# Will this change to a Trainium2 kernel pass its check?

The kernel runs 3 model parts in a row (ast, sdxl, stablelm) on the 8 cores of one Trainium2 chip. It is written with Tile and Bass and kept as a source tree under src/, which a build step joins into one file. The check builds it, runs it in the instruction-level simulator with the race detector on, and compares the outputs with a reference. The source before the change passes.

## The change

~~~diff
--- a/src/ast/attention.py
+++ b/src/ast/attention.py
@@ -6,7 +6,7 @@
     mem, w = env.mem, {n: env.ins["ast_w_" + n][i] for n in ("q", "k", "v", "o", "up", "down")}
     own, weights = selfattention.load(env, SPLIT, KT, w["q"], w["k"], w["v"]), {}
     hT = mem.tile("hT", [P, 2, KT, HALF], BF16)
-    norm.to_features(env, x, D, stats, EPS, lambda: cols["g_a"], lambda: cols["b_a"], hT[:].rearrange("p a k t -> p k a t"), busy=8 if i else 4)
+    norm.to_features(env, x, D, stats, EPS, lambda: cols["g_a"], lambda: cols["b_a"], hT[:].rearrange("p a k t -> p k a t"), busy=9 if i else 4)
     bias.ready()
     def load():
         if loads:
@@ -14,7 +14,7 @@
         weights["o"] = env.stream.load(w["o"], O_CUTS, run=1)
         weights["up"] = env.stream.load(w["up"], UP_CUTS[: EARLY[i]])
     x, stats = selfattention.run(
-        env, SPLIT, hT, x, KT, own, weights, mem.tile("x_mid", [TOK, D], F32), rows["o"], busy=(12, 4)[i], bias=bias, bias_v=lambda: late["b_v"], loads=(load,), waiting=waiting)
+        env, SPLIT, hT, x, KT, own, weights, mem.tile("x_mid", [TOK, D], F32), rows["o"], busy=(12, 10)[i], bias=bias, bias_v=lambda: late["b_v"], loads=(load,), waiting=waiting)
     weights["up"].pieces += env.stream.load(w["up"], UP_CUTS[EARLY[i] :]).pieces
     weights["down"] = env.stream.load(w["down"], DOWN_CUTS, run=1)
     return x, stats, weights
--- a/src/ast/ffn.py
+++ b/src/ast/ffn.py
@@ -8,7 +8,7 @@
 def run(env, i, x, stats, weights, cols, rows, out, again=None):
     nc, mem, w_up, w_down = env.nc, env.mem, weights["up"], weights["down"]
     hT = mem.tile("hT", [P, KT, TOK], BF16)
-    norm.to_features(env, x, D, stats, EPS, lambda: cols["g_m"], lambda: cols["b_m"], hT)
+    norm.to_features(env, x, D, stats, EPS, lambda: cols["g_m"], lambda: cols["b_m"], hT, busy=9)
     bias, row, blocks = cols["b_up"], rows["down"], project.blocks(D)
     acttables.use(env, acttables.GELU)
     hid = mem.tile("hid", [P, TILES, TOK], BF16)
--- a/src/common/arena.py
+++ b/src/common/arena.py
@@ -5,7 +5,7 @@
     "scores": (0, 2), "turned": (4, 5), "mixed": (6, 7),
     "second": (4, 5),
     "spare": (0, 1, 2, 3),
-    "cross": (0, 2), "cross_turned": (4, 5), "cross_mixed": (6, 7),
+    "cross": (0, 1, 2), "cross_turned": (4, 5), "cross_mixed": (6, 7),
     "lm_product": (0, 1, 2, 3, 4, 5), "lm_turn": (6, 7),
     "lm_scores": (0, 1), "lm_turned": (2, 3), "lm_mixed": (4, 5), "lm_out": (6, 7),
 }
--- a/src/common/crossattend.py
+++ b/src/common/crossattend.py
@@ -1,23 +1,23 @@
 from src.common.env import ACT, ALU, AXIS, BF16, F32, HEAD, P, TOK
 from src.common.order import pipeline
-GROUP = 7
+GROUP = 4
 def cross_attend(env, heads, keys_of, value_of, mix, second_half):
     nc, mem = env.nc, env.mem
     s, p, pT = {}, {}, {}
     size = lambda g: min(heads - GROUP * g, GROUP)
     def scores(g):
-        s[g] = mem.bank([TOK, 8, P], F32, ring="cross")
+        s[g] = mem.bank([TOK, GROUP, P], F32, ring="cross")
         for i in range(size(g)):
             h = GROUP * g + i
             nc.tensor.matmul(s[g][:, i, :], lhsT=env.queries[:, h // 2, h % 2, :], rhs=keys_of(h // 2), start=True, stop=True)
     def weigh(g):
         n, top = size(g), mem.tile("top", [TOK, 8], F32)
         nc.vector.tensor_reduce(out=top[:, :n], in_=s[g][:, :n, :], axis=AXIS.X, op=ALU.max, negate=True)
-        p[g] = mem.tile("p8", [TOK, 8, P], BF16)
+        p[g] = mem.tile("p4", [TOK, GROUP, P], BF16)
         for i in range(n):
             nc.scalar.activation(p[g][:, i, :], s[g][:, i, :], ACT.Exp, bias=top[:, i : i + 1])
     def flip(g):
-        turned, pT[g] = mem.bank([P, 8, TOK], BF16, ring="cross_turned"), mem.tile("pT8", [P, 8, TOK], BF16)
+        turned, pT[g] = mem.bank([P, GROUP, TOK], BF16, ring="cross_turned"), mem.tile("pT4", [P, GROUP, TOK], BF16)
         for i in range(size(g)):
             nc.tensor.transpose(turned[:, i, :], p[g][:, i, :], env.ident[:TOK, :TOK])
         nc.vector.tensor_copy(pT[g][:, : size(g)], turned[:, : size(g)])
@@ -31,5 +31,5 @@
         view = lambda t: t.rearrange("q (h e) -> q h e", e=HEAD)
         nc.vector.tensor_tensor(
             view(mix[:, HEAD * h0 : HEAD * (h0 + n)]), view(acc[:, : HEAD * n]), inv[:, :n].unsqueeze(2).to_broadcast([TOK, n, HEAD]), op=ALU.mult)
-    pipeline([(flip, 1), (scores, 0), (weigh, 0), (lambda g: g == 0 and second_half(), 0), (mix_in, 1)], -(-heads // GROUP))
+    pipeline([(scores, 0), (weigh, 0), (lambda g: g == 1 and second_half(), 0), (flip, 1), (mix_in, 2)], -(-heads // GROUP))
 
--- a/src/sdxl/cross_attention.py
+++ b/src/sdxl/cross_attention.py
@@ -5,7 +5,7 @@
     mem = env.mem
     w_o = env.stream.load(env.ins["sdxl_w_co"], SQUARE_CUTS)
     hT = mem.tile("hT", [P, KT, TOK], BF16)
-    norm.to_features(env, x, D, stats, EPS, lambda: cols["g_c"], lambda: cols["b_c"], hT)
+    norm.to_features(env, x, D, stats, EPS, lambda: cols["g_c"], lambda: cols["b_c"], hT, busy=11)
     qkv.queries(env, w_q, hT, KT, 0)
     mix = mem.tile("mix", [TOK, D], BF16)
     crossattend.cross_attend(env, HEADS, source.key, source.value, mix, lambda: qkv.queries(env, w_q, hT, KT, 1))
--- a/src/sdxl/ffn.py
+++ b/src/sdxl/ffn.py
@@ -10,7 +10,7 @@
     w_down = env.stream.load(env.ins["sdxl_w_down"], DOWN_CUTS, run=1)
     loads()
     hT = env.mem.tile("hT", [P, 2, KT, spreadffn.HALF], BF16)
-    norm.to_features(env, x, D, stats, EPS, lambda: cols["g_m"], lambda: cols["b_m"], hT[:].rearrange("p a k t -> p k a t"))
+    norm.to_features(env, x, D, stats, EPS, lambda: cols["g_m"], lambda: cols["b_m"], hT[:].rearrange("p a k t -> p k a t"), busy=11)
     acttables.use(env, acttables.GELU)
     halves, arrival = spreadffn.share(env, hT, KT, PLACES)
     env.stream.hold_for(arrival)
--- a/src/sdxl/plan.py
+++ b/src/sdxl/plan.py
@@ -12,7 +12,7 @@
         ("flat", KT * CORES * TOK, 2, "sdxl.qkv", "sdxl.qkv"), ("kept", 2 * CORES * TOK, 1, "sdxl.qkv", "sdxl.qkv"),
         ("kT", 2 * CORES * TOK, 2, "sdxl.qkv", "sdxl.attend"), ("values", 12 * SPLIT.width, 1, "sdxl.qkv", "sdxl.attend"), ("p", 2 * CORES * TOK, 4, "sdxl.attend", "sdxl.attend"),
         ("full", 12 * SPLIT.own, 1, "sdxl.attend", "sdxl.out"), ("shared", 6 * 64, 1, "sdxl.attend", "sdxl.out"),
-        ("p8", 2 * 8 * P, 2, "sdxl.cross", "sdxl.cross"), ("pT8", 2 * 8 * TOK, 2, "sdxl.cross", "sdxl.cross"),
+        ("p4", 2 * 4 * P, 3, "sdxl.cross", "sdxl.cross"), ("pT4", 2 * 4 * TOK, 3, "sdxl.cross", "sdxl.cross"),
         ("mix", 2 * D, 1, "sdxl.attend", "sdxl.co"), ("mixT", 2 * KT * TOK, 1, "sdxl.attend", "sdxl.co"),
         ("hid", 2 * MINE // P * CORES * TOK, 1, "sdxl.gate_up", "sdxl.down"),
         ("gelu", 4 * 4 * TOK, 3, "sdxl.gate_up", "sdxl.gate_up"),
--- a/src/sdxl/self_attention.py
+++ b/src/sdxl/self_attention.py
@@ -10,6 +10,6 @@
         weights["o"] = env.stream.load(env.ins["sdxl_w_o"], O_CUTS, run=1)
         weights["cq"] = env.stream.load(env.ins["sdxl_w_cq"], SQUARE_CUTS)
     x, stats = selfattention.run(
-        env, SPLIT, hT, x, KT, own, weights, mem.tile("x_self", [TOK, D], F32), row, busy=4, loads=(load,), waiting=waiting)
+        env, SPLIT, hT, x, KT, own, weights, mem.tile("x_self", [TOK, D], F32), row, busy=24, loads=(load,), waiting=waiting)
     return x, stats, weights["cq"]
 
--- a/src/stablelm/enter.py
+++ b/src/stablelm/enter.py
@@ -13,7 +13,7 @@
             half = env.net.region(("r2a", "r2b")[g], CORES * HALF * OWN).rearrange("p (r f) -> p r f", r=CORES)
             arrivals.append(env.net.gather(half, zT[:, g * HALF : (g + 1) * HALF, :].rearrange("p k t -> p (k t)"), "R p f -> S p R f"))
             halves.append(half.rearrange("p r (k t) -> p r k t", t=OWN))
-    norm.turned(env, x, SRC, stats, EPS, finish)
+    norm.turned(env, x, SRC, stats, EPS, finish, busy=10)
     nc.gpsimd.tensor_copy(x[:, SRC:], x[:, : D - SRC])
     slices = env.net.region("r1b", D, rows=TOK).rearrange("p (r c) -> p r c", r=CORES)
     env.net.scatter(slices, x[:], "R p (S c) -> S p R c", arrivals[1])
~~~

## Review

The diff regroups cross attention from 7 to 4 heads, reorders its pipeline, gives the ring "cross" a third bank, and sets several busy counts. This look opens src/common/crossattend.py whole: which tiles do mix_in and second_half use, and which of them are PSUM banks?

~~~text
$ cat -n src/common/crossattend.py | sed -n '1,40p'
1	from src.common.env import ACT, ALU, AXIS, BF16, F32, HEAD, P, TOK
2	from src.common.order import pipeline
3	GROUP = 7
4	def cross_attend(env, heads, keys_of, value_of, mix, second_half):
5	    nc, mem = env.nc, env.mem
6	    s, p, pT = {}, {}, {}
7	    size = lambda g: min(heads - GROUP * g, GROUP)
8	    def scores(g):
9	        s[g] = mem.bank([TOK, 8, P], F32, ring="cross")
10	        for i in range(size(g)):
11	            h = GROUP * g + i
12	            nc.tensor.matmul(s[g][:, i, :], lhsT=env.queries[:, h // 2, h % 2, :], rhs=keys_of(h // 2), start=True, stop=True)
13	    def weigh(g):
14	        n, top = size(g), mem.tile("top", [TOK, 8], F32)
15	        nc.vector.tensor_reduce(out=top[:, :n], in_=s[g][:, :n, :], axis=AXIS.X, op=ALU.max, negate=True)
16	        p[g] = mem.tile("p8", [TOK, 8, P], BF16)
17	        for i in range(n):
18	            nc.scalar.activation(p[g][:, i, :], s[g][:, i, :], ACT.Exp, bias=top[:, i : i + 1])
19	    def flip(g):
20	        turned, pT[g] = mem.bank([P, 8, TOK], BF16, ring="cross_turned"), mem.tile("pT8", [P, 8, TOK], BF16)
21	        for i in range(size(g)):
22	            nc.tensor.transpose(turned[:, i, :], p[g][:, i, :], env.ident[:TOK, :TOK])
23	        nc.vector.tensor_copy(pT[g][:, : size(g)], turned[:, : size(g)])
24	    def mix_in(g):
25	        n, h0, acc = size(g), GROUP * g, mem.bank([TOK, GROUP * (HEAD + 1)], F32, ring="cross_mixed")
26	        inv, sums = mem.tile("inv", [TOK, 8], F32), acc[:, GROUP * HEAD : GROUP * HEAD + n]
27	        for i in range(n):
28	            nc.tensor.matmul(acc[:, HEAD * i : HEAD * (i + 1)], lhsT=pT[g][:, i, :], rhs=value_of(h0 + i), start=True, stop=True)
29	            nc.tensor.matmul(sums[:, i : i + 1], lhsT=pT[g][:, i, :], rhs=env.one[:], start=True, stop=True)
30	        nc.vector.reciprocal(inv[:, :n], sums)
31	        view = lambda t: t.rearrange("q (h e) -> q h e", e=HEAD)
32	        nc.vector.tensor_tensor(
33	            view(mix[:, HEAD * h0 : HEAD * (h0 + n)]), view(acc[:, : HEAD * n]), inv[:, :n].unsqueeze(2).to_broadcast([TOK, n, HEAD]), op=ALU.mult)
34	    pipeline([(flip, 1), (scores, 0), (weigh, 0), (lambda g: g == 0 and second_half(), 0), (mix_in, 1)], -(-heads // GROUP))
~~~

Those lines show mix_in taking a bank of ring "cross_mixed" and tiles inv and mix; second_half is a callback whose tiles they do not show. The banks of cross_attend come from mem.bank with rings of src/common/arena.py, which the diff changes. How does that file place and release a bank, and which rings share banks 0, 1 and 2?

~~~text
$ cat -n src/common/arena.py | sed -n '1,75p'
1	ALIGN = 64
2	BANK = 2048
3	RINGS = {
4	    "one": (0, 1, 2, 3, 4, 5, 6, 7),
5	    "scores": (0, 2), "turned": (4, 5), "mixed": (6, 7),
6	    "second": (4, 5),
7	    "spare": (0, 1, 2, 3),
8	    "cross": (0, 2), "cross_turned": (4, 5), "cross_mixed": (6, 7),
9	    "lm_product": (0, 1, 2, 3, 4, 5), "lm_turn": (6, 7),
10	    "lm_scores": (0, 1), "lm_turned": (2, 3), "lm_mixed": (4, 5), "lm_out": (6, 7),
11	}
12	def place(buffers, stages, late):
13	    at = {name: i for i, name in enumerate(stages)}
14	    placed, offsets, ends = [], {}, []
15	    is_late = lambda key: at[buffers[key][2]] >= at[late]
16	    for key in sorted(buffers, key=lambda key: (is_late(key), -buffers[key][0])):
17	        if is_late(key) and not ends:
18	            ends.append(max(o + n for o, n, _, _ in placed))
19	        size, copies, first, last = buffers[key]
20	        size = -(-size // ALIGN) * ALIGN
21	        born, dies = at[first], at[last]
22	        assert born <= dies, key
23	        offsets[key] = []
24	        for _ in range(copies):
25	            taken = sorted((o, o + n) for o, n, b, d in placed if b <= dies and born <= d)
26	            spot = 0
27	            for lo, hi in taken:
28	                if spot + size <= lo:
29	                    break
30	                spot = max(spot, hi)
31	            placed.append((spot, size, born, dies))
32	            offsets[key].append(spot)
33	    return offsets, ends[0], max(o + n for o, n, _, _ in placed)
34	class Arena:
35	    def __init__(self, stack, tc, buffers, stages, late):
36	        self.offsets, self.early_end, self.late_end = place(buffers, stages, late)
37	        self.limits = {key: entry[0] for key, entry in buffers.items()}
38	        self.turn, self.ring_turn = dict.fromkeys(self.offsets, 0), dict.fromkeys(RINGS, 0)
39	        self.scope = ""
40	        self.pool = stack.enter_context(tc.sbuf_pool(name="arena", bufs=1))
41	        self.psum = stack.enter_context(tc.psum_pool(name="banks", bufs=1))
42	    def tile(self, name, shape, dtype):
43	        key = (self.scope, name) if (self.scope, name) in self.offsets else ("", name)
44	        size = 4 if "32" in str(dtype) else 2
45	        for n in shape[1:]:
46	            size *= n
47	        assert size <= self.limits[key], (key, size, self.limits[key])
48	        spots = self.offsets[key]
49	        self.turn[key] += 1
50	        return self.pool.tile(shape, dtype, name=name, offset=spots[(self.turn[key] - 1) % len(spots)])
51	    def bank_at(self, shape, dtype, place):
52	        return self.psum.tile(shape, dtype, name="bank%d" % place, offset=BANK * place)
53	    def bank(self, shape, dtype, ring="one"):
54	        places = RINGS[ring]
55	        self.ring_turn[ring] += 1
56	        return self.psum.tile(shape, dtype, name=ring, offset=BANK * places[(self.ring_turn[ring] - 1) % len(places)])
~~~

src/common/arena.py line 56 places each bank by ring turn alone, so a bank may overlap one still in use; line 4 "one", line 5 "scores", line 7 "spare", line 9 "lm_product" and line 10 "lm_scores" and "lm_turned" share banks among 0 to 2 with "cross". Which lines of src/ take banks, call cross_attend, queries or to_features, define pipeline, or read busy?

~~~text
$ grep -rnE '\.bank\(|bank_at\(|def pipeline|cross_attend\(|queries\(|busy|warm\.' src
src/sdxl/self_attention.py:13:        env, SPLIT, hT, x, KT, own, weights, mem.tile("x_self", [TOK, D], F32), row, busy=4, loads=(load,), waiting=waiting)
src/sdxl/layer.py:23:            at_queries()
src/sdxl/memory.py:19:            ps = self.env.mem.bank([P, 8, P], BF16, ring="spare")
src/sdxl/memory.py:24:        ps, own = self.env.mem.bank([P, MINE], F32, ring="spare"), self.env.mem.tile("own_c" + name, [P, MINE], BF16)
src/sdxl/memory.py:34:            ps = self.env.mem.bank([P, PAIRS // 2, P], BF16, ring="spare")
src/sdxl/cross_attention.py:9:    qkv.queries(env, w_q, hT, KT, 0)
src/sdxl/cross_attention.py:11:    crossattend.cross_attend(env, HEADS, source.key, source.value, mix, lambda: qkv.queries(env, w_q, hT, KT, 1))
src/common/norm.py:23:def turned(env, x, d, stats, eps, finish, busy=8):
src/common/norm.py:25:    keep_warm(env, busy)
src/common/norm.py:30:    banks = [mem.bank([P, -(-kt // 2), t], BF16) for _ in range(2)]
src/common/norm.py:35:def to_features(env, x, d, stats, eps, gain, bias, out, busy=8):
src/common/norm.py:44:    turned(env, x, d, stats, eps, finish, busy)
src/common/warm.py:3:    ps = env.mem.bank([P, 512], F32, ring=ring)
src/common/arena.py:51:    def bank_at(self, shape, dtype, place):
src/common/spreadffn.py:19:    banks = [[mem.bank([P, THIRDS, CORES * 16], F32) for _ in weights] for _ in range(DEPTH)]
src/common/spreadffn.py:47:        part, banks = mem.tile("part", [P, TILES, n1 - n0], BF16), [mem.bank([P, n1 - n0], F32) for _ in range(TILES)]
src/common/spreadffn.py:66:        ps = mem.bank([TOK, n1 - n0], F32)
src/common/order.py:7:def pipeline(steps, count, ticks=None):
src/common/project.py:9:    bank = bank or env.mem.bank([P, 512], F32, ring=ring)
src/common/project.py:16:    banks = [env.mem.bank([TOK, n1 - n0], F32) for n0, n1 in columns]
src/common/selfattention.py:16:def run(env, split, hT, x, kt, own, weights, out, row, busy, bias=None, bias_v=None, loads=(), waiting=None):
src/common/selfattention.py:23:    keep_warm(env, busy)
src/common/vectors.py:30:            turned = self.env.mem.bank([P, m], BF16)
src/common/ownheads.py:14:        bank = lambda n: mem.bank_at([P, 512], F32, n)
src/common/crossattend.py:4:def cross_attend(env, heads, keys_of, value_of, mix, second_half):
src/common/crossattend.py:9:        s[g] = mem.bank([TOK, 8, P], F32, ring="cross")
src/common/crossattend.py:20:        turned, pT[g] = mem.bank([P, 8, TOK], BF16, ring="cross_turned"), mem.tile("pT8", [P, 8, TOK], BF16)
src/common/crossattend.py:25:        n, h0, acc = size(g), GROUP * g, mem.bank([TOK, GROUP * (HEAD + 1)], F32, ring="cross_mixed")
src/common/attend.py:12:        self.scores = [mem.bank([P, 2, 512], F32, ring="scores") for _ in range(2)]
src/common/attend.py:13:        self.flips = [mem.bank([P, 512], F32, ring="turned") for _ in range(2)]
src/common/attend.py:14:        self.accs = [mem.bank([P, 512], F32, ring="mixed") for _ in range(2)]
src/common/attend.py:96:        ps = env.mem.bank([P, 4, TOK], BF16)
src/common/attend.py:101:    ps = env.mem.bank([P, 2, TOK], BF16)
src/common/attend.py:111:    banks = [mem.bank([P, half, t], BF16) for _ in range(2)]
src/common/qkv.py:3:def queries(env, w, hT, kt, g):
src/ast/attention.py:9:    norm.to_features(env, x, D, stats, EPS, lambda: cols["g_a"], lambda: cols["b_a"], hT[:].rearrange("p a k t -> p k a t"), busy=8 if i else 4)
src/ast/attention.py:17:        env, SPLIT, hT, x, KT, own, weights, mem.tile("x_mid", [TOK, D], F32), rows["o"], busy=(12, 4)[i], bias=bias, bias_v=lambda: late["b_v"], loads=(load,), waiting=waiting)
src/ast/ffn.py:15:    ups = [mem.bank([P, GROUP, TOK], F32) for _ in range(TILES // GROUP)]
src/ast/ffn.py:16:    downs = [mem.bank([TOK, n1 - n0], F32) for n0, n1 in blocks]
src/stablelm/tables.py:44:            ps = mem.bank([P, 4, TOK], BF16)
(47 lines in all)
~~~

The grep showed cross_attend called at src/sdxl/cross_attention.py line 11 with qkv.queries as callback, and busy reaching keep_warm from src/common/norm.py line 25 and src/common/selfattention.py line 23. It pointed to src/common/warm.py line 3, which takes a bank. Does a larger busy take more banks, or only write one bank more often?

~~~text
$ cat -n src/common/warm.py | sed -n '1,10p'
1	from src.common.env import F32, P
2	def keep_warm(env, n, ring="one"):
3	    ps = env.mem.bank([P, 512], F32, ring=ring)
4	    for _ in range(n):
5	        env.nc.tensor.matmul(ps[:], lhsT=env.ident[:], rhs=env.fuel[:], start=True, stop=True)
~~~

The same grep pointed to src/common/qkv.py line 3, the definition of queries, which src/sdxl/cross_attention.py line 11 passes as second_half. Which ring and how many banks does it take, and which tile does it write for which heads?

~~~text
$ cat -n src/common/qkv.py | sed -n '1,30p'
1	from src.common import project
2	from src.common.env import ALU, HEAD
3	def queries(env, w, hT, kt, g):
4	    half = kt // 2
5	    ps, _ = project.columns_out(env, w, hT, kt, g * half, (g + 1) * half, ring=("one", "second")[g])
6	    for head in range(2):
7	        rows = slice(HEAD * head, HEAD * head + HEAD)
8	        env.nc.vector.tensor_scalar(env.queries[rows, g * half : (g + 1) * half, head, :], ps[rows], 0.125, None, op0=ALU.mult)
~~~

warm.py line 3 takes one bank per call whatever n is; qkv.py line 5 gives g=1 one columns_out result from ring "second", and line 8 fills half the pairs of env.queries. Hazards: scores reading unfilled pairs, banks 4 and 5, bank 1, slots p4 and pT4, SBUF placement. How does pipeline, in src/common/order.py line 7 by the grep, order steps by lag?

~~~text
$ cat -n src/common/order.py | sed -n '1,30p'
1	from concourse import bass, mybir
2	def bare(instruction):
3	    return instruction.ins if isinstance(instruction, bass.BassInstruction) else instruction
4	def after(env, later, earlier):
5	    info = mybir.DependencyInfo(mybir.DependencyClass.Sync, mybir.DependencyReason.DATA)
6	    env.tc.add_manual_dep(bare(later), bare(earlier).name, info, reason="order")
7	def pipeline(steps, count, ticks=None):
8	    for tick in ticks or range(count + max(delay for _, delay in steps)):
9	        for step, delay in steps:
10	            if 0 <= tick - delay < count:
11	                step(tick - delay)
~~~

The placement of p4 and pT4 follows in part from src/sdxl/plan.py, which the diff changes and whose entries src/common/arena.py line 12 places by size and stage. What are D, KT, HEADS and the sizes, copies and stages of the tiles live in "sdxl.cross"?

~~~text
$ cat -n src/sdxl/plan.py | sed -n '1,50p'
1	from src.common.env import CORES, P, TOK
2	from src.sdxl.config import D, KT, MEM_D, MINE, SPLIT
3	STAGES = ["sdxl." + s for s in ("norm", "qkv", "attend", "out", "cq", "cross", "co", "gate_up", "down")]
4	def buffers():
5	    table = (
6	        ("cols", 4 * 70, 1, "setup", "sdxl.gate_up"), ("direct", 2 * 60, 1, "setup", "sdxl.norm"), ("packed", 2 * P, 1, "setup", "sdxl.norm"),
7	        ("rows", 2 * D, 1, "setup", "sdxl.down"),
8	        ("mem_in", 2 * MEM_D, 1, "ast0.qkv", "ast1.norm"), ("memT", 2 * MEM_D, 1, "ast1.norm", "ast1.norm"),
9	        ("own_ck", D // 4, 1, "ast1.norm", "ast1.attend"), ("own_cv", D // 4, 1, "ast1.norm", "ast1.attend"), ("mem_kT", 2 * D, 1, "sdxl.qkv", "sdxl.cross"),
10	        ("x_self", 4 * D, 1, "sdxl.out", "sdxl.co"), ("x_cross", 4 * D, 1, "sdxl.co", "sdxl.down"),
11	        ("z", 2 * D, 1, "sdxl.norm", "sdxl.gate_up"), ("hT", 2 * KT * TOK, 1, "sdxl.norm", "sdxl.gate_up"),
12	        ("flat", KT * CORES * TOK, 2, "sdxl.qkv", "sdxl.qkv"), ("kept", 2 * CORES * TOK, 1, "sdxl.qkv", "sdxl.qkv"),
13	        ("kT", 2 * CORES * TOK, 2, "sdxl.qkv", "sdxl.attend"), ("values", 12 * SPLIT.width, 1, "sdxl.qkv", "sdxl.attend"), ("p", 2 * CORES * TOK, 4, "sdxl.attend", "sdxl.attend"),
14	        ("full", 12 * SPLIT.own, 1, "sdxl.attend", "sdxl.out"), ("shared", 6 * 64, 1, "sdxl.attend", "sdxl.out"),
15	        ("p8", 2 * 8 * P, 2, "sdxl.cross", "sdxl.cross"), ("pT8", 2 * 8 * TOK, 2, "sdxl.cross", "sdxl.cross"),
16	        ("mix", 2 * D, 1, "sdxl.attend", "sdxl.co"), ("mixT", 2 * KT * TOK, 1, "sdxl.attend", "sdxl.co"),
17	        ("hid", 2 * MINE // P * CORES * TOK, 1, "sdxl.gate_up", "sdxl.down"),
18	        ("gelu", 4 * 4 * TOK, 3, "sdxl.gate_up", "sdxl.gate_up"),
19	        ("part", 2 * 6 * 512, 2, "sdxl.down", "sdxl.down"), 
20	    )
21	    return {("sdxl", name): rest for name, *rest in table}
~~~

order.py lines 8 to 11 run steps by tick in list order, so second_half(1) follows scores(1) and precedes scores(2); plan.py keeps hT to "sdxl.gate_up", but does not print D, KT or HEADS. Which values do those have, where is env.fuel, read by warm.py line 5, set, and which lines use queries, place's early_end and late_end?

~~~text
$ grep -rnE 'fuel|keep_warm\(|"queries"|queries =|early_end|late_end|"inv"|"top"|^(D|KT|HEADS|TOK|CORES|MINE)\b.*=|p8|pT8|late=|HEADS,|KT,.*=|ring="s' src
src/sdxl/self_attention.py:13:        env, SPLIT, hT, x, KT, own, weights, mem.tile("x_self", [TOK, D], F32), row, busy=4, loads=(load,), waiting=waiting)
src/sdxl/config.py:2:D = 1280
src/sdxl/config.py:3:KT = D // 128
src/sdxl/config.py:4:HEADS = 20
src/sdxl/config.py:6:MINE = HIDDEN // 8
src/sdxl/plan.py:15:        ("p8", 2 * 8 * P, 2, "sdxl.cross", "sdxl.cross"), ("pT8", 2 * 8 * TOK, 2, "sdxl.cross", "sdxl.cross"),
src/sdxl/memory.py:3:MINE = D // CORES
src/sdxl/memory.py:19:            ps = self.env.mem.bank([P, 8, P], BF16, ring="spare")
src/sdxl/memory.py:24:        ps, own = self.env.mem.bank([P, MINE], F32, ring="spare"), self.env.mem.tile("own_c" + name, [P, MINE], BF16)
src/sdxl/memory.py:34:            ps = self.env.mem.bank([P, PAIRS // 2, P], BF16, ring="spare")
src/sdxl/ffn.py:8:    env.stream.narrow(env.mem.late_end)
src/sdxl/ffn.py:19:    keep_warm(env, ARRIVAL)
src/sdxl/cross_attention.py:3:from src.sdxl.config import D, EPS, HEADS, KT, SQUARE_CUTS
src/sdxl/cross_attention.py:11:    crossattend.cross_attend(env, HEADS, source.key, source.value, mix, lambda: qkv.queries(env, w_q, hT, KT, 1))
src/schedule.py:16:    env.stream = Stream(env, mem.early_end, SBUF_BYTES)
src/common/norm.py:25:    keep_warm(env, busy)
src/common/warm.py:2:def keep_warm(env, n, ring="one"):
src/common/warm.py:5:        env.nc.tensor.matmul(ps[:], lhsT=env.ident[:], rhs=env.fuel[:], start=True, stop=True)
src/common/arena.py:36:        self.offsets, self.early_end, self.late_end = place(buffers, stages, late)
src/common/spreadffn.py:65:            keep_warm(env, 4)
src/common/selfattention.py:23:    keep_warm(env, busy)
src/common/selfattention.py:33:    keep_warm(env, 6)
src/common/consts.py:14:    env.fuel = mem.tile("fuel", [P, 512], BF16)
src/common/consts.py:15:    nc.vector.memset(env.fuel[:], 0.0)
src/common/consts.py:19:    env.queries = env.mem.tile("queries", [P, 10, 2, TOK], BF16)
src/common/plan.py:6:    "ident": (2 * P, 1), "eps": (64, 2), "ones": (2 * 3 * 96, 1), "one": (2, 1), "fuel": (2 * 512, 1), "stats": (6 * 4 * 5, 2), "mv": (8, 4), "rstd": (4, 4),
src/common/plan.py:7:    "top": (32, 6), "sums": (32, 4), "inv": (32, 4),
src/common/plan.py:10:    "queries": (2 * 10 * 2 * 96, 1, "sdxl.cross"), "pT": (2 * 6 * P, 3, "sdxl.attend"),
src/common/env.py:7:CORES = 8
src/common/env.py:9:TOK = 96
src/common/crossattend.py:14:        n, top = size(g), mem.tile("top", [TOK, 8], F32)
src/common/crossattend.py:16:        p[g] = mem.tile("p8", [TOK, 8, P], BF16)
src/common/crossattend.py:20:        turned, pT[g] = mem.bank([P, 8, TOK], BF16, ring="cross_turned"), mem.tile("pT8", [P, 8, TOK], BF16)
src/common/crossattend.py:26:        inv, sums = mem.tile("inv", [TOK, 8], F32), acc[:, GROUP * HEAD : GROUP * HEAD + n]
src/common/attend.py:12:        self.scores = [mem.bank([P, 2, 512], F32, ring="scores") for _ in range(2)]
src/common/attend.py:16:        self.tops = [mem.tile("top", [P, 1], F32) for _ in range(4)]
src/common/attend.py:17:        self.sums, self.invs = ([mem.tile(name, [P, TILES], F32) for _ in range(self.groups)] for name in ("sums", "inv"))
src/common/attend.py:109:    keep_warm(env, 3)
src/common/attend.py:114:    keep_warm(env, 3)
src/ast/config.py:3:D = 768
(59 lines in all)
~~~

src/sdxl/config.py gives D 1280 and HEADS 20, so KT is 10; consts.py lines 14 and 19 set fuel and queries by mem.tile, and schedule.py line 16 gives early_end to Stream. The value of late was not shown. What do the docs say on tiles placed at overlapping offsets, their release, and the order of instructions on an engine?

~~~text
$ grep -rnE 'overlap|releas|program order|in order|reorder|priority|deadlock' docs
(library or docs, not printed)
~~~

The docs grep pointed to docs/SKILL.md line 167: tc.manual_schedule for engine order, and an offset parameter for tiles never live together; the overlap rule itself was not shown. src/schedule.py line 16 hands early_end to Stream. What is late there, and does that file set manual_schedule, so that program order stands on each engine?

~~~text
$ cat -n src/schedule.py | sed -n '1,60p'
1	from src.ast import layer as ast_layer
2	from src.ast.config import D as AST_D
3	from src.common import acttables, consts, plan
4	from src.common.arena import Arena
5	from src.common.env import BF16, F32, SBUF_BYTES, TOK, Env
6	from src.common.exchange import Net
7	from src.common.small import Small
8	from src.common.stream import Stream
9	from src.sdxl import layer as sdxl_layer
10	from src.sdxl.config import D as SDXL_D
11	from src.stablelm import layer as stablelm_layer
12	from src.stablelm.config import D as LM_D
13	def run(stack, tc, ins, outs):
14	    env = Env(tc, ins, outs)
15	    mem = env.mem = Arena(stack, tc, plan.buffers(), plan.stages(), plan.LATE)
16	    env.stream = Stream(env, mem.early_end, SBUF_BYTES)
17	    env.net = Net(env, stack, plan.REGIONS, plan.RESULTS, plan.EXCHANGES)
18	    env.pid = env.nc.sync.partition_id()
19	    stack.enter_context(tc.manual_schedule())
20	    acttables.use(env, acttables.EXP)
21	    first, rest, others = Small(env, "small0"), Small(env, "small1"), Small(env, "small2")
22	    consts.build(env)
23	    x, stats = ast_layer.enter(env)
24	    vectors = ast_layer.Vectors(env, first, rest)
25	    sdxl, lm = sdxl_layer.Layer(env, others), stablelm_layer.Layer(env, others)
26	    asts = [ast_layer.Layer(env, i, vectors) for i in range(2)]
27	    env.stream.between = {1: rest} | {5 + i: group for i, group in enumerate(others.split(2))}
28	    lm.folded.clear()
29	    x, stats, weights = asts[0].attention(x, stats, loads=lambda: sdxl.scoped(sdxl.source.load), waiting=lambda: consts.build_late(env))
30	    mem.scope = "ast0"
31	    x, stats = asts[0].ffn(x, stats, weights, mem.tile("x_end", [TOK, AST_D], F32))
32	    x, stats, weights = asts[1].attention(x, stats, waiting=lambda: sdxl.scoped(sdxl.source.make))
33	    lm.scoped(lm.tables.prepare)
34	    mem.scope = "ast"
35	    y0 = mem.tile("y0", [TOK, SDXL_D], BF16)
36	    for cols in (sdxl.cols, lm.cols):
37	        cols.get(next(iter(cols.at)))
38	    _, stats = asts[1].ffn(x, stats, weights, y0, again=(slice(0, 384), slice(384, 512)))
39	    mem.scope = "lm"
40	    y1 = mem.tile("x2", [TOK, LM_D], BF16)
41	    def at_gates(arrival):
42	        lm.scoped(lm.load_rest)
43	        env.net.result("y0", y0[:, :AST_D], outs[0], arrival)()
44	    stats = sdxl.run(
45	        y0, stats, y1, at_queries=lambda: lm.scoped(lm.tables.build),
46	        next_layer=(lambda: lm.scoped(lm.load_first), at_gates, lambda: lm.scoped(lm.fold_first), lm.aside))
47	    lm.run(y1, stats, lambda arrival: env.net.result("y1", y1[:, :SDXL_D], outs[1], arrival, parts=2))
~~~

schedule.py line 19 sets manual_schedule, and line 15 takes LATE from the module imported at line 3 from src.common; its value was not shown. src/common/plan.py, printed in the earlier grep, holds it likely. Which stage is LATE, and which tiles below 1024 bytes can the smaller p4 and pT4 displace, so that early_end or late_end moves?

~~~text
$ cat -n src/common/plan.py | sed -n '1,60p'
1	from src.ast import plan as ast_plan
2	from src.common.env import P
3	from src.sdxl import plan as sdxl_plan
4	from src.stablelm import plan as stablelm_plan
5	SHARED = {
6	    "ident": (2 * P, 1), "eps": (64, 2), "ones": (2 * 3 * 96, 1), "one": (2, 1), "fuel": (2 * 512, 1), "stats": (6 * 4 * 5, 2), "mv": (8, 4), "rstd": (4, 4),
7	    "top": (32, 6), "sums": (32, 4), "inv": (32, 4),
8	}
9	UNTIL = {
10	    "queries": (2 * 10 * 2 * 96, 1, "sdxl.cross"), "pT": (2 * 6 * P, 3, "sdxl.attend"),
11	    "both": (12, 1, "sdxl.attend"), "mine": (8, 1, "sdxl.attend"), "units": (2 * 15 * P, 1, "sdxl.attend"),
12	}
13	REGIONS = {"r0a": 8192, "r0b": 8192, "r1a": 4096, "r2a": 7680, "r2b": 7680} | {"r1b": 4096, "r3a": 4096, "r3b": 2560, "r4": 1024}
14	LATE = "sdxl.gate_up"
15	RESULTS = {"y0": (768, 768), "y1": (768, 1280)}
16	EXCHANGES = 36
17	def stages():
18	    return ["setup", *ast_plan.STAGES, *sdxl_plan.STAGES, *stablelm_plan.STAGES]
19	def buffers():
20	    order = stages()
21	    out = {("", name): (size, copies, order[0], order[-1]) for name, (size, copies) in SHARED.items()}
22	    out |= {("", name): (size, copies, order[0], last) for name, (size, copies, last) in UNTIL.items()}
23	    out |= {("", name): (size, 1, order[0], order[-1]) for name, size in REGIONS.items()}
24	    return out | ast_plan.buffers() | sdxl_plan.buffers() | stablelm_plan.buffers()
~~~

LATE is "sdxl.gate_up", after "sdxl.cross", so p4 and pT4 are early tiles; REGIONS entries, at least 1024 bytes, sort ahead of both, a 1024-byte tie keeping dictionary order. What remains is each reuse of a bank or slot: do the libraries' lines on tile offsets say that an overlapping tile waits for the users of the older one?

~~~text
$ grep -rnE '(offset.*(overlap|releas|wait|users|byte))|overlap.*(tile|releas|wait)|manual_schedule' lib/concourse
(library or docs, not printed)
~~~

The grep pointed to lib/concourse/tile_autobufs.py lines 3614 and 3791: one speaks of live tiles that overlap, the other, in a comment that runs on past the line shown, of an allocation's dependency on overlapping earlier releases. Their full conditions were not read. Worked order: banks 0,1,2,0,1 for scores, 4,5,4,5,4 for flips, 6,7,6,7,6 for mixes; each reuse follows the older tile's last access. Does the check confirm that?

## Verdict

1. The change cuts groups from 7 to 4 heads, moves second_half to g=1, flips at lag 1, mixes at lag 2, and raises busy counts.
2. Queries: config.py gives D 1280 and HEADS 20, so KT is 10; qkv.py lines 4-8 fill pairs 0-4, heads 0-9, first. Groups 0 and 1 need heads 0-7. order.py lines 8-11 run second_half(1) at tick 1, before scores(2) at tick 2, which needs heads 8-11. schedule.py line 19 sets manual_schedule. Closed.
3. PSUM: a score tile is 4*128*4 = 2048 bytes, one BANK of arena.py. scores(3) reuses bank 0 at tick 3, after weigh(0) at tick 0. Ring "second" shares bank 4 or 5 with flips; queries evacuates it inside second_half(1), ahead of flip(0) in the same tick. Closed in program order.
4. Slots: p4 of group 3 follows flip(0), pT4 of group 3 follows mix_in(0); three copies suffice.
5. Warmth: warm.py line 3 takes one bank for any n, so ring turns stay; consts.py line 15 fills fuel.
6. SBUF: the pair shrinks from 4096+3072 to 3072+2304 bytes. Small tiles may shift; the exact early_end was not computed, so memory stays open but weighs little.
7. An overlap dependency was seen in one grep line (tile_autobufs.py line 3791), not read in full and not shown to be the one for tiles placed by offset. The heaviest risk, step 2, comes out safe: likely passes.

Forecast: passes.

## The check

~~~text
tile_stack_ast_sdxl_stablelm.py: 45 modules, 1732 lines
Relative error of output 0 in the simulator: 3.851e-03
Relative error of output 1 in the simulator: 4.680e-03
Relative error of output 2 in the simulator: 4.831e-03
1 passed
~~~

## What the pass rests on

The check passed with output errors of at most 4.831e-03. The choice with most weight is second_half at g == 1: it fills pairs 5 to 9 before scores(2) needs pair 5. The earlier grep showed env.queries made at src/common/consts.py line 19. Does that file also clear queries, so that an early read would give zeros rather than unwritten bytes?

~~~text
$ cat -n src/common/consts.py | sed -n '1,30p'
1	from concourse.masks import make_identity
2	from src.common import headsplit
3	from src.common.env import BF16, F32, HEAD, P, TOK
4	def build(env):
5	    nc, mem = env.nc, env.mem
6	    env.ident = mem.tile("ident", [P, P], BF16)
7	    make_identity(nc, env.ident[:])
8	    env.ones = mem.tile("ones", [P, 3, TOK], BF16)
9	    nc.vector.memset(env.ones[:], 0.0)
10	    for i in range(3):
11	        nc.vector.memset(env.ones[32 * i : 32 * i + 1, i, :], 1.0)
12	    env.one = mem.tile("one", [P, 1], BF16)
13	    nc.vector.memset(env.one[:], 1.0)
14	    env.fuel = mem.tile("fuel", [P, 512], BF16)
15	    nc.vector.memset(env.fuel[:], 0.0)
16	    env.wide = [mem.tile("pT", [P, 6, P], BF16) for _ in range(3)]
17	def build_late(env):
18	    headsplit.build(env)
19	    env.queries = env.mem.tile("queries", [P, 10, 2, TOK], BF16)
20	    env.nc.gpsimd.memset(env.queries[HEAD:, :, 0, :].bitcast(F32), 0.0)
21	    env.nc.gpsimd.memset(env.queries[:HEAD, :, 1, :].bitcast(F32), 0.0)
~~~

No line printed so far gives the tolerance of the comparison, only the three relative errors of the passing run. Does the log of the last check state a limit beside those errors?

~~~text
$ grep -rnE '[Tt]oler|limit|[Ee]rror|assert|passed' check.log
(not printed)
~~~

A patch needs the pipeline line as it stands in src/ after the change. Which line of src/common/crossattend.py holds second_half, and does any other line of src/ touch env.queries besides those already printed?

~~~text
$ grep -rnE 'second_half|env\.queries' src
src/common/consts.py:19:    env.queries = env.mem.tile("queries", [P, 10, 2, TOK], BF16)
src/common/consts.py:20:    env.nc.gpsimd.memset(env.queries[HEAD:, :, 0, :].bitcast(F32), 0.0)
src/common/consts.py:21:    env.nc.gpsimd.memset(env.queries[:HEAD, :, 1, :].bitcast(F32), 0.0)
src/common/crossattend.py:4:def cross_attend(env, heads, keys_of, value_of, mix, second_half):
src/common/crossattend.py:12:            nc.tensor.matmul(s[g][:, i, :], lhsT=env.queries[:, h // 2, h % 2, :], rhs=keys_of(h // 2), start=True, stop=True)
src/common/crossattend.py:34:    pipeline([(scores, 0), (weigh, 0), (lambda g: g == 1 and second_half(), 0), (flip, 1), (mix_in, 2)], -(-heads // GROUP))
src/common/qkv.py:8:        env.nc.vector.tensor_scalar(env.queries[rows, g * half : (g + 1) * half, head, :], ps[rows], 0.125, None, op0=ALU.mult)
~~~

consts.py lines 20 and 21 clear rows 64 up for head index 0 and rows below 64 for index 1; the grep showed qkv.py line 8 as the other writer by that name, and check.log printed no tolerance. Does moving second_half one group later leave the matmuls of group 2 on unwritten query rows?

The safety rests on second_half running at g == 1, in the tick before scores(2). Group 2 holds heads 8 to 11, and heads 10 and 11 read pair 5 of env.queries, whose own-head rows src/common/qkv.py line 8 writes for g=1. With g == 2 the list order puts scores(2) ahead of second_half in the same tick, and under manual_schedule that order stands. The matmul at crossattend.py line 12 would then read rows that consts.py lines 20 and 21 leave unwritten.

~~~diff
--- a/src/common/crossattend.py
+++ b/src/common/crossattend.py
@@ -31,5 +31,5 @@
         view = lambda t: t.rearrange("q (h e) -> q h e", e=HEAD)
         nc.vector.tensor_tensor(
             view(mix[:, HEAD * h0 : HEAD * (h0 + n)]), view(acc[:, : HEAD * n]), inv[:, :n].unsqueeze(2).to_broadcast([TOK, n, HEAD]), op=ALU.mult)
-    pipeline([(scores, 0), (weigh, 0), (lambda g: g == 1 and second_half(), 0), (flip, 1), (mix_in, 2)], -(-heads // GROUP))
+    pipeline([(scores, 0), (weigh, 0), (lambda g: g == 2 and second_half(), 0), (flip, 1), (mix_in, 2)], -(-heads // GROUP))
 
~~~

Bad read: the simulator likely reports an uninitialized read of the queries tile by a matmul at src/common/crossattend.py line 12, for head 10 in group 2; the build itself likely goes through.

~~~text
tile_stack_ast_sdxl_stablelm.py: 45 modules, 1732 lines
E   concourse.bass_interp.WorkerFailure: Worker process crashed during simulation: 1 (exit code 1), 2 (exit code 1), 3 (exit code 1), 4 (exit code 1), 5 (exit code 1), 6 (exit code 1), 7 (exit code 1), 8 (exit code 1)
E   Worker 1 raised RuntimeError: Attempt to read data for sbuf tensor queries_277 (id: 55) accessed memory that's partially uninitialized [len(self.mem_ids) = 288]
E   caused by RuntimeError: in instruction I-6247: OpDebugInfo(OpDebugInfoData { op_name: None, tensorizer_id: None, filename: Some("tile_stack_ast_sdxl_stablelm.py"), lineno: Some(1124), bass_funcname: Some("common_crossattend__cross_attend.<locals>.scores"), kernel_name: Some("test_tile_stack_ast_sdxl_stablelm:timed_kernel"), 
E   (The other workers' errors are in this exception's `raised`, and on stderr.)
1 failed
~~~

## Why

In the changed src/common/crossattend.py, second_half runs at g == 1, one tick before scores(2). KT is 10, so the first call of queries in src/common/qkv.py fills pairs 0 to 4 of the tile queries, enough for heads 0 to 9; groups 0 and 1 need heads 0 to 7. Group 2 holds heads 8 to 11, and heads 10 and 11 read pair 5, which the second call fills. This version passed; with g == 2 as the one alteration, the simulator reported a partially uninitialized read of queries in scores. The runs do not isolate the bank rings, the p4 and pT4 slots, the SBUF placement or the busy counts. In the source before the change and in the version that passed, second_half stood ahead of the first scores group reaching head 10; where it stood behind that group, the run failed.

Read before the verdict: src/common/crossattend.py:1-40, src/common/arena.py:1-75, src/common/warm.py:1-10, src/common/qkv.py:1-30, src/common/order.py:1-30, src/sdxl/plan.py:1-50, src/schedule.py:1-60, src/common/plan.py:1-60.
